# Will this change to a Trainium2 kernel pass its check?

The kernel runs 3 model parts in a row (gptneo, difft, gpt2xl) on the 8 cores of one Trainium2 chip. It is written with Tile and Bass and kept as a source tree under src/, which a build step joins into one file. The check builds it, runs it in the instruction-level simulator with the race detector on, and compares the outputs with a reference. The source before the change passes.

## The change

~~~diff
--- a/src/common/consts.py
+++ b/src/common/consts.py
@@ -4,7 +4,7 @@
 from src.common.stream import Load, landed
 from src.loads import J
 NEG = -1e30
-IDENT, MASK_D, MASK_F, SEL16, ROT, SELX, SEL6, HEADS, SEQ, COLS = 0, 128, 256, 384, 400, 496, 544, 552, 680, 728
+IDENT, MASK_D, MASK_F, SEL16, ROT, SELX, SEL6, SUM, HSEL, COLS = 0, 128, 256, 384, 400, 496, 544, 552, 808, 810
 def table():
     t = np.zeros((128, COLS), np.float32)
     i, j = np.arange(128)[:, None], np.arange(128)[None, :]
@@ -16,8 +16,9 @@
         t[48 + f, ROT + f], t[f, ROT + 48 + f] = -1, 1
         t[2 * f + 1, SELX + f] = 1
     t[:, SEL6 : SEL6 + 6] = i % 6 == np.arange(6)[None, :]
-    t[:, HEADS : HEADS + 128] = i % 2 == j // 64
-    t[:, SEQ : SEQ + 48] = i // 2 == np.arange(48)[None, :]
+    for half in range(2):
+        t[:, SUM + 128 * half : SUM + 128 * half + 128] = (i % 64 == j % 64) & (j // 64 == half)
+        t[:, HSEL + half] = np.arange(128) // 64 == half
     return t
 def loads(k):
     return [Load("cst", k.m.cst[:], k.nc.inline_tensor(table(), name="cst_table")[:, :])]
@@ -27,7 +28,7 @@
     m.sel16 = m.cb[:, SEL16 : SEL16 + 16]
     m.rot = m.cb[:96, ROT : ROT + 96]
     m.selx, m.sel6 = m.cb[:, SELX : SELX + 48], m.cb[:48, SEL6 : SEL6 + 6]
-    m.headsel, m.own_seq = m.cb[:96, HEADS : HEADS + 128], m.cb[:96, SEQ : SEQ + 48]
+    m.sumsel = [m.cb[:, SUM + 128 * half : SUM + 128 * half + 128] for half in range(2)]
 def fill(k):
     k.dve.memset(k.m.ones[:], 1.0)
     k.dve.memset(k.m.eps[:], EPS).then_inc(k.s.cst_v, 1)
@@ -36,6 +37,7 @@
     m, s, dve = k.m, k.s, k.dve
     landed(dve, k, J["cst"])
     dve.tensor_copy(out=m.ident[:], in_=m.cst[:, IDENT : IDENT + 128])
+    dve.tensor_copy(out=m.hsel[:], in_=m.cst[:, HSEL : HSEL + 2])
     dve.tensor_copy(out=m.cb[:], in_=m.cst[:]).then_inc(s.cst_v, 1)
     for eng in (k.pe, k.act, k.pool):
         eng.wait_ge(s.cst_v, 2)
--- a/src/gpt2xl/attn.py
+++ b/src/gpt2xl/attn.py
@@ -1,86 +1,108 @@
 from src.common.ctx import ACT, ALU, AX, BF16, G
 from src.common.stream import landed
-from src.gpt2xl.config import B, E, HP, S, SCALE
+from src.gpt2xl.config import B, E, H, HP, S, SCALE
 from src.gpt2xl.keys import SLOTS
 from src.loads import J
-R = 2 * B
+def heads(k, h):
+    return k.act.copy if h < 2 else k.dve.tensor_copy
 def scores(k, at, n):
     m, s, pe, dve = k.m, k.s, k.pe, k.dve
-    pe.wait_ge(s.q_v, 4)
+    dve.wait_ge(s.in_v, 6)
+    dve.memset(m.ptd[:], 0.0).then_inc(s.xa_v, 1)
+    pe.wait_ge(s.q_v, 6)
     for u in (at["keys", SLOTS - 2], at["keys", SLOTS - 1]):
         pe.wait_ge(s.gfree[u % G], u // G + 1)
+    for sp in range(2):
+        for b in range(B):
+            last = pe.matmul(k.bank[4 + sp][:, b * 8 : b * 8 + 8], m.x_k[:, b * 2 + sp, :], m.qd[:, b, :, :], start=True, stop=True)
+    last.then_inc(s.xa_pe, 1)
+    for eng in (k.act, dve):
+        eng.wait_ge(s.xa_pe, 1)
+    for h in range(H):
+        q = slice(32 * h, 32 * h + 32)
+        for sp in range(2):
+            src = k.bank[4 + sp][q, : B * 8].rearrange("p (b h u) -> p h u b", h=H, u=2)[:, h]
+            last = heads(k, h)(out=m.x_s[q, 2 * sp : 2 * sp + 2, :], in_=src)
+        if h % 2:
+            last.then_inc((s.xa_a, s.xa_v)[h // 2], 1)
+    pe.wait_ge(s.xa_v, 2)
+    pe.wait_ge(s.xa_a, 1)
+    for u in range(4):
+        pe.transpose(k.bank[6][:B, u * S : u * S + S], m.x_s[:, u, :], m.ident[:])
     for hp in range(HP):
-        for b in range(B):
-            col = (hp * B + b) * 2
-            last = pe.matmul(k.bank[4][:, col : col + 2], m.x_k[:, b * HP + hp, :], m.qd[:, hp, b, :], start=True, stop=True)
-    last.then_inc(s.xa_pe, 1)
-    dve.wait_ge(s.xa_pe, 1)
-    dve.tensor_copy(out=m.x_s[:].rearrange("s g r -> s (g r)"), in_=k.bank[4][:, : HP * R]).then_inc(s.xa_v, 1)
-    for hp in range(HP):
-        pe.matmul(k.bank[5][:R, 256 + hp : 257 + hp], m.kd[:, hp, :], m.ones[:, 0:1], start=True, stop=True)
-    pe.wait_ge(s.xa_v, 1)
-    for hp in range(HP):
-        last = pe.transpose(k.bank[5][:R, hp * S : hp * S + S], m.x_s[:, hp, :], m.ident[:])
+        last = pe.matmul(k.bank[4][:B, hp * 2 : hp * 2 + 2], m.kd[:, hp, :], m.hsel[:], start=True, stop=True)
     last.then_inc(s.xa_pe, 1)
 def softmax(k, at, n):
     m, s, act, dve = k.m, k.s, k.act, k.dve
-    past = k.bank[5][:R, : HP * S].rearrange("r (g s) -> r g s", g=HP)
-    me = k.bank[5][:R, 256 : 256 + HP]
+    past = k.bank[6][:B, :].rearrange("b (u h t) -> b h u t", u=4, h=H)
+    me = k.bank[4][:B, :H]
     dve.wait_ge(s.xa_pe, 2)
-    dve.reduce_max(out=m.x_mx[:], in_=past, axis=AX.X).then_inc(s.xa_v, 1)
-    dve.wait_ge(s.xa_v, 2)
+    dve.tensor_reduce(out=m.x_mx[:], in_=past, axis=AX.XY, op=ALU.max).then_inc(s.xa_v, 1)
+    dve.wait_ge(s.xa_v, 3)
     dve.tensor_tensor(out=m.x_m2[:], in0=m.x_mx[:], in1=me, op=ALU.max).then_inc(s.xa_v, 1)
-    dve.wait_ge(s.xa_v, 3)
+    dve.wait_ge(s.xa_v, 4)
     dve.tensor_scalar(out=m.x_nm[:], in0=m.x_m2[:], scalar1=-SCALE, scalar2=None, op0=ALU.mult).then_inc(s.xa_v, 1)
-    dve.wait_ge(s.xa_v, 4)
+    dve.wait_ge(s.xa_v, 5)
     dve.scalar_tensor_tensor(out=m.x_t[:], in0=me, scalar=SCALE, in1=m.x_nm[:], op0=ALU.mult, op1=ALU.add).then_inc(s.xa_v, 1)
     act.wait_ge(s.xa_v, 5)
-    for hp in range(HP):
-        act.activation(
-            out=m.x_p[:, hp, :], in_=past[:, hp, :], func=ACT.Exp, scale=SCALE, bias=m.x_nm[:, hp : hp + 1], accum_out=m.x_r[:, hp : hp + 1]
-        ).then_inc(s.xa_a, 1)
+    for h in range(H):
+        last = act.activation(
+            out=m.x_p[:, :, h, :], in_=past[:, h], func=ACT.Exp, scale=SCALE, bias=m.x_nm[:, h : h + 1], accum_out=m.x_r[:, h : h + 1]
+        )
+    last.then_inc(s.xa_a, 1)
+    act.wait_ge(s.xa_v, 6)
     act.activation(out=m.x_es[:], in_=m.x_t[:], func=ACT.Exp).then_inc(s.xa_a, 1)
     dve.wait_ge(s.xa_a, 3)
     dve.tensor_tensor(out=m.x_den[:], in0=m.x_r[:], in1=m.x_es[:], op=ALU.add).then_inc(s.xa_v, 1)
-    dve.wait_ge(s.xa_v, 6)
+    dve.wait_ge(s.xa_v, 7)
     dve.reciprocal(out=m.x_ri[:], in_=m.x_den[:]).then_inc(s.xa_v, 1)
-    dve.wait_ge(s.xa_v, 7)
+    dve.wait_ge(s.xa_v, 8)
+    ri = m.x_ri[:].unsqueeze(1).unsqueeze(3).to_broadcast([B, 4, H, 32])
+    dve.tensor_tensor(out=m.x_p[:], in0=m.x_p[:], in1=ri, op=ALU.mult).then_inc(s.xa_v, 1)
+    dve.tensor_tensor(out=m.x_psf[:], in0=m.x_es[:], in1=m.x_ri[:], op=ALU.mult).then_inc(s.xa_v, 1)
+    dve.wait_ge(s.xa_v, 10)
+    dve.tensor_copy(out=m.x_psx[:], in_=m.x_psf[:].unsqueeze(2).to_broadcast([B, H, E])).then_inc(s.xa_v, 1)
+def mix(k, at, n):
+    m, s, pe, act, dve = k.m, k.s, k.pe, k.act, k.dve
+    pT = k.bank[5][:].bitcast(BF16)
+    pe.wait_ge(s.xa_v, 9)
+    for u in range(4):
+        pe.transpose(pT[:, u * B : u * B + B], m.x_p[:, u].rearrange("b h t -> b (h t)"), m.identb[:B, :B])
+    pe.wait_ge(s.xa_v, 11)
     for hp in range(HP):
-        dve.tensor_scalar(out=m.x_p[:, hp, :], in0=m.x_p[:, hp, :], scalar1=m.x_ri[:, hp : hp + 1], scalar2=None, op0=ALU.mult).then_inc(s.xa_v, 1)
-    dve.tensor_tensor(out=m.x_psf[:], in0=m.x_es[:], in1=m.x_ri[:], op=ALU.mult).then_inc(s.xa_v, 1)
-def mix(k, at, n):
-    m, s, pe, dve = k.m, k.s, k.pe, k.dve
-    pe.wait_ge(s.xa_v, 10)
-    pT = k.bank[6][:].bitcast(BF16)
-    for hp in range(HP):
-        last = pe.transpose(pT[:, hp * R : hp * R + R], m.x_p[:, hp, :], m.identb[:R, :R])
+        last = pe.transpose(pT[:, (4 + hp) * B : (5 + hp) * B], m.x_psx[:, 2 * hp : 2 * hp + 2, :].rearrange("b h e -> b (h e)"), m.identb[:B, :B])
     last.then_inc(s.xa_pe, 1)
-    dve.wait_ge(s.xa_v, 10)
-    for hp in range(HP):
-        dve.tensor_scalar(out=m.dm[:, hp, :], in0=m.own_seq, scalar1=m.x_psf[:, hp : hp + 1], scalar2=None, op0=ALU.mult).then_inc(s.xa_v, 1)
-    dve.wait_ge(s.xa_pe, 3)
-    dve.tensor_copy(out=m.x_pT[:].rearrange("s g r -> s (g r)"), in_=pT[:, : HP * R]).then_inc(s.xa_v, 1)
+    for eng in (act, dve):
+        eng.wait_ge(s.xa_pe, 3)
+    for h in range(H):
+        q = slice(32 * h, 32 * h + 32)
+        last = heads(k, h)(out=m.ptd[q, :, :, h].rearrange("p b u -> p u b"), in_=pT[q, : 4 * B].rearrange("p (u b) -> p u b", u=4))
+        if h % 2:
+            last.then_inc((s.xa_a, s.xa_v)[h // 2], 1)
+    dve.wait_ge(s.xa_a, 4)
+    dve.tensor_tensor(
+        out=m.x_tv[:], in0=pT[:, 4 * B : 6 * B], in1=m.x_qkv[:, 2 * HP :, :].rearrange("p g b -> p (g b)"), op=ALU.mult
+    ).then_inc(s.xa_v, 1)
     landed(pe, k, J["x_v"])
-    pe.wait_ge(s.xa_v, 13)
-    pe.matmul(k.bank[6][:, : HP * B], m.headsel, m.dm[:].rearrange("r g b -> r (g b)"), start=True, stop=True).then_inc(s.xa_pe, 1)
-    for hp in range(HP):
-        for b in range(B):
-            col = (hp * B + b) * 2
-            last = pe.matmul(k.bank[4][:, col : col + 2], m.x_v[:, b, hp * 128 : hp * 128 + 128], m.x_pT[:, hp, 2 * b : 2 * b + 2], start=True, stop=True)
+    pe.wait_ge(s.xa_a, 4)
+    pe.wait_ge(s.xa_v, 12)
+    for b in range(B):
+        for sp in range(2):
+            rhs = m.ptd[:, b, 2 * sp : 2 * sp + 2, :]
+            last = pe.matmul(k.bank[4][:, b * 8 : b * 8 + 8], m.x_v[:, b * 2 + sp, :], rhs, start=sp == 0, stop=sp == 1)
     last.then_inc(s.xa_pe, 1)
-    dve.wait_ge(s.xa_pe, 4)
-    dve.tensor_tensor(
-        out=m.x_tv[:], in0=k.bank[6][:, : HP * B], in1=m.x_qkv[:, 2 * HP :, :].rearrange("p g b -> p (g b)"), op=ALU.mult
-    ).then_inc(s.xa_v, 1)
-    dve.wait_ge(s.xa_v, 14)
+    for half, (eng, copy, sem) in enumerate(((act, act.copy, s.xa_a), (dve, dve.tensor_copy, s.xa_v))):
+        q = slice(E * half, E * half + E)
+        eng.wait_ge(s.xa_pe, 4)
+        copy(out=m.x_x[q, :, :], in_=k.bank[4][q, : B * 8].rearrange("p (b u h) -> p u h b", u=2, h=H)[:, half]).then_inc(sem, 1)
+    pe.wait_ge(s.xa_a, 5)
+    pe.wait_ge(s.xa_v, 14)
+    for half in range(2):
+        last = pe.matmul(k.bank[6][:, : HP * B], m.sumsel[half], m.x_x[:, half::2, :], start=half == 0, stop=half == 1)
+    last.then_inc(s.xa_pe, 1)
     dve.wait_ge(s.xa_pe, 5)
-    for half in range(2):
-        part = slice(half * E, half * E + E)
-        past = k.bank[4][part, : HP * R].rearrange("p (g b h) -> p g b h", g=HP, h=2)[:, :, :, half]
-        dve.tensor_tensor(
-            out=m.x_mix[part, :, :], in0=past, in1=m.x_tv[part, :].rearrange("p (g b) -> p g b", g=HP), op=ALU.add
-        ).then_inc(s.xa_v, 1)
-    dve.wait_ge(s.xa_v, 16)
+    dve.tensor_tensor(out=m.x_mix[:].rearrange("p g b -> p (g b)"), in0=k.bank[6][:, : HP * B], in1=m.x_tv[:], op=ALU.add).then_inc(s.xa_v, 1)
+    dve.wait_ge(s.xa_v, 15)
     dve.tensor_scalar(
         out=m.x_mix[E:, HP - 1, :], in0=m.x_mix[E:, HP - 1, :], scalar1=m.x_core[E:, 6:7], scalar2=None, op0=ALU.mult
     ).then_inc(s.xa_v, 1)
--- a/src/gpt2xl/blocks.py
+++ b/src/gpt2xl/blocks.py
@@ -19,7 +19,7 @@
     exchange.scatter_rows(k, part, k.m.x_recv[:], rx, exchange.buffer(k, x)[1], A)
     return n
 def oproj(k, at, n):
-    k.pe.wait_ge(k.s.xa_v, 17)
+    k.pe.wait_ge(k.s.xa_v, 16)
     landed(k.pe, k, J["x_wo"])
     return partial(k, n, [k.m.x_mix[:, hp, :] for hp in range(HP)], [k.m.x_wo[:, hp, :] for hp in range(HP)], E["x0"], k.s.a2a_x0)
 def up(k, at, n):
--- a/src/gpt2xl/enter.py
+++ b/src/gpt2xl/enter.py
@@ -51,9 +51,9 @@
         dve.wait_ge(s.gfull[b], (n + half) // G + 1)
         dve.wait_ge(s.in_v, 4 + half)
         ps = k.bank[b][:P, : 8 * B].rearrange("p (c t) -> p c t", c=8)
-        dve.tensor_tensor(out=m.x_ta[:], in0=ps, in1=cols(G_A + 8 * half, 8, B), op=ALU.mult).then_inc(s.gfree[b], 1)
+        dve.tensor_tensor(out=m.x_ta[:P], in0=ps, in1=cols(G_A + 8 * half, 8, B), op=ALU.mult).then_inc(s.gfree[b], 1)
         dve.wait_ge(s.gfree[b], (n + half) // G + 1)
-        dve.tensor_tensor(out=m.x_h[:, half * 8 : half * 8 + 8, :], in0=m.x_ta[:], in1=cols(B_A + 8 * half, 8, B), op=ALU.add).then_inc(s.in_v, 1)
+        dve.tensor_tensor(out=m.x_h[:, half * 8 : half * 8 + 8, :], in0=m.x_ta[:P], in1=cols(B_A + 8 * half, 8, B), op=ALU.add).then_inc(s.in_v, 1)
     b = (n + 2) % G
     dve.wait_ge(s.gfull[b], (n + 2) // G + 1)
     dve.tensor_tensor(
--- a/src/gpt2xl/keys.py
+++ b/src/gpt2xl/keys.py
@@ -1,8 +1,8 @@
 from src.common.ctx import BF16, G
 from src.common.stream import landed
-from src.gpt2xl.config import B, HP
+from src.gpt2xl.config import B
 from src.loads import J
-SLOTS = B * HP // 8
+SLOTS = B * 2 // 8
 def turn(k, at, n, u):
     at["keys", u] = n
     m, s, pe = k.m, k.s, k.pe
--- a/src/gpt2xl/plan.py
+++ b/src/gpt2xl/plan.py
@@ -2,9 +2,8 @@
 from concourse import bass
 from src.common import arena
 from src.common.ctx import BF16, F32
-from src.common.stream import RING, Load
-from src.gpt2xl.config import A, B, C, COLS, D, E, H, HID, HP, LAST, M, P, S, STEP, VECS4
-from src.loads import J
+from src.common.stream import Load
+from src.gpt2xl.config import A, B, C, COLS, D, E, H, HID, HP, LAST, M, P, STEP, VECS4
 def core_table():
     t = np.zeros((8, 128, 8), np.float32)
     for r in range(8):
@@ -13,21 +12,23 @@
         t[r, :, A] = r == 7
     return t.reshape(8 * 128, 8)
 def matrices(k, keys, qkv, out, up, down):
-    arena.row(k, keys, ("x_k", [S, B * HP, 128], BF16))
+    arena.row(k, keys, ("x_k", [128, B * 2, 128], BF16))
     arena.row(k, qkv, ("x_wq", [P, C, COLS], BF16), ("x_wk", [P, C, COLS], BF16), ("x_wv", [P, C, COLS], BF16))
-    arena.row(k, qkv, ("x_v", [S, B, H * E], BF16))
+    arena.row(k, qkv, ("x_v", [128, B * 2, 128], BF16))
     arena.row(k, up, ("x_up", [P, C, HID], BF16))
     arena.row(k, down, ("x_dn", [128, M, D], BF16))
     return arena.row(k, out, ("x_wo", [128, HP, D], BF16), ("yrow", [80, 2048], BF16))
 def work(k, at):
+    at = arena.row(k, at, ("xo", [16, 1536], BF16))
+    arena.row(k, at, ("ptd", [128, B, 4, H], BF16))
     return arena.row(
         k, at,
-        ("x3n", [128, D], BF16), ("xo", [16, 1536], BF16), ("x_h", [P, C, B], BF16), ("x_bn", [128, 4, 6], F32), ("x_mv", [128, 2], F32),
-        ("x_ln", [128, 1], F32), ("x_rs", [128, 1], F32), ("x_ta", [P, 8, B], F32), ("x_own", [P, C, A], F32), ("x_qkv", [128, 6, B], F32),
-        ("qd", [128, HP, B, 2], BF16), ("kd", [128, HP, B * 2], F32), ("x_s", [S, HP, B * 2], F32), ("x_p", [96, HP, S], BF16),
-        ("x_pT", [S, HP, 96], BF16), ("dm", [96, HP, B], BF16), ("x_mx", [96, HP], F32), ("x_m2", [96, HP], F32), ("x_nm", [96, HP], F32),
-        ("x_r", [96, HP], F32), ("x_t", [96, HP], F32), ("x_es", [96, HP], F32), ("x_den", [96, HP], F32), ("x_ri", [96, HP], F32),
-        ("x_psf", [96, HP], F32), ("x_tv", [128, HP * B], F32), ("x_mix", [128, HP, B], BF16), ("x_h2", [P, 8, C, A], BF16),
+        ("x_ta", [128, 8, B], F32), ("x3n", [128, D], BF16), ("x_h", [P, C, B], BF16), ("x_bn", [128, 4, 6], F32), ("x_mv", [128, 2], F32),
+        ("x_ln", [128, 1], F32), ("x_rs", [128, 1], F32), ("x_own", [P, C, A], F32), ("x_qkv", [128, 6, B], F32),
+        ("qd", [128, B, H, 2], BF16), ("kd", [128, HP, B], F32), ("x_s", [128, 4, B], F32), ("x_p", [B, 4, H, 32], BF16),
+        ("x_psx", [B, H, E], BF16), ("x_x", [128, H, B], BF16), ("x_mx", [B, H], F32), ("x_m2", [B, H], F32), ("x_nm", [B, H], F32),
+        ("x_r", [B, H], F32), ("x_t", [B, H], F32), ("x_es", [B, H], F32), ("x_den", [B, H], F32), ("x_ri", [B, H], F32),
+        ("x_psf", [B, H], F32), ("x_tv", [128, HP * B], F32), ("x_mix", [128, HP, B], BF16), ("x_h2", [P, 8, C, A], BF16),
         ("x_pre", [128, M, B], F32), ("x_hid", [128, M, B], BF16), ("y2T", [P, C, A], BF16),
     )
 def small(k):
@@ -41,28 +42,23 @@
         Load("x_b_up", m.vrow4[6:VECS4, :], vec("b_up")[: HID - LAST].rearrange("(c p) -> c p", p=128)),
         Load("x_b_last", m.vrow5[:], vec("b_up")[HID - LAST :].rearrange("(c p) -> c p", c=1)),
     ]
-def past(k, name):
-    dst = k.nc.dram_tensor(f"past_{name}", [S, B, H * E], BF16)
-    setattr(k, f"past_{name}", dst)
-    src = k.ins[f"gpt2xl_{name}_past"].rearrange("b h s e -> s b h e")
-    head = lambda h: src[:, :, bass.ds(k.pid * 3 + h, 1), :].rearrange("s b h e -> s b (h e)")
-    return [Load(f"{name}{h}", dst[:, :, h * E : h * E + E], head(h)) for h in range(H)]
-def copied(k, name):
-    return [(k.s.ld[J[f"{name}{h}"] % RING], 16 * (J[f"{name}{h}"] // RING + 1)) for h in range(H)]
-def past_loads(k):
-    return [*past(k, "k"), *past(k, "v")]
+def cache(k, name, dst, gate):
+    src = k.ins[f"gpt2xl_{name}_past"][:, bass.ds(k.pid * 3, H), :, :].rearrange("b h (t u) e -> (h t) b (u e)", u=4)
+    return [Load(f"x_{name}", dst.rearrange("p (b u) e -> p b (u e)", u=2), src, gate)]
+def tall(name, dst, src, gate):
+    return [Load(name, dst[:96], src[:96], gate), Load(name + "_4", dst[96:], src[96:], gate)]
 def rows(k, name):
     return k.ins["gpt2xl_w_" + name].rearrange("(c p) n -> p c n", p=P)
 def qkv_loads(k, gate):
-    return [Load("x_w" + n, getattr(k.m, "x_w" + n)[:], rows(k, n)[:, :, bass.ds(k.pid * STEP, COLS)], gate) for n in "qkv"]
+    return [ld for n in "qkv" for ld in tall("x_w" + n, getattr(k.m, "x_w" + n)[:], rows(k, n)[:, :, bass.ds(k.pid * STEP, COLS)], gate)]
 def out_load(k, gate):
     return [Load("x_wo", k.m.x_wo[:], k.ins["gpt2xl_w_o"][bass.ds(k.pid * STEP, COLS), :].rearrange("(c p) n -> p c n", p=128), gate)]
 def key_load(k, gate):
-    return [Load("x_k", k.m.x_k[:].rearrange("s b e -> s (b e)"), k.past_k[:, :, :].rearrange("s b e -> s (b e)"), gate + copied(k, "k"))]
+    return cache(k, "k", k.m.x_k[:], gate)
 def value_load(k, gate):
-    return [Load("x_v", k.m.x_v[:].rearrange("s b e -> s (b e)"), k.past_v[:, :, :].rearrange("s b e -> s (b e)"), gate + copied(k, "v"))]
+    return cache(k, "v", k.m.x_v[:], gate)
 def up_load(k, gate):
-    return [Load("x_up", k.m.x_up[:], rows(k, "up"), gate)]
+    return tall("x_up", k.m.x_up[:], rows(k, "up"), gate)
 def down_loads(k, gate):
     down = k.ins["gpt2xl_w_down"]
     return [
--- a/src/gpt2xl/qkv.py
+++ b/src/gpt2xl/qkv.py
@@ -23,10 +23,9 @@
     dve.wait_ge(s.gfree[b], n // G + 1)
     dve.wait_ge(s.q_v, 1)
     for half in range(2):
-        part = slice(half * E, half * E + E)
-        dve.tensor_copy(out=m.qd[part, :, :, half], in_=m.x_qkv[part, 0:HP, :]).then_inc(s.q_v, 1)
-    dve.wait_ge(s.q_v, 3)
-    key = m.x_qkv[:, HP : 2 * HP, :].unsqueeze(3).to_broadcast([128, HP, B, 2])
-    dve.tensor_tensor(out=m.kd[:].rearrange("p g (b h) -> p g b h", h=2), in0=m.qd[:], in1=key, op=ALU.mult).then_inc(s.q_v, 1)
+        for par in range(HP):
+            dst = m.qd[half * E : half * E + E, :, par::2, half].rearrange("p b g -> p g b")
+            dve.tensor_copy(out=dst, in_=m.x_qkv[par * E : par * E + E, 0:HP, :]).then_inc(s.q_v, 1)
+    dve.tensor_tensor(out=m.kd[:], in0=m.x_qkv[:, 0:HP, :], in1=m.x_qkv[:, HP : 2 * HP, :], op=ALU.mult).then_inc(s.q_v, 1)
     return n + 1
 
--- a/src/layout.py
+++ b/src/layout.py
@@ -15,7 +15,7 @@
     k.base = (k.nc.sbuf_usable_end - k.nc.sbuf_bytes_remaining + 31) // 32 * 32
     part = arena.row(
         k, 0,
-        ("cb", [128, consts.COLS], BF16), ("ident", [128, 128], F32), ("ones", [128, 128], F32), ("eps", [128, 1], F32),
+        ("cb", [128, consts.COLS], BF16), ("ident", [128, 128], F32), ("hsel", [128, 2], F32), ("ones", [128, 128], F32), ("eps", [128, 1], F32),
         ("vc1", [128, neo.VECS], F32), ("vc2", [128, dif.VECS], F32), ("vc3", [xl.P, xl.VECS], F32), ("vc4", [128, xl.VECS4], F32), ("vc5", [xl.LAST, 1], F32),
         ("lamc", [dif.E, 4], F32), ("lamp", [dif.E, 2], F32), ("lame", [128, 2], F32), ("cutv", [128, 2], F32),
         ("x_core", [128, 8], F32), ("selown", [128, xl.A], BF16), ("x3", [128, xl.D], BF16),
--- a/src/loads.py
+++ b/src/loads.py
@@ -3,10 +3,9 @@
     "x2", "wo",
     "d_g_a", "d_g_m", "lam", "x_core", "x_g_a", "x_b_a", "x_b_o", "x_g_m", "x_b_m", "x_b_down", "x_b_q", "x_b_k", "x_b_v", "x_b_up", "x_b_last",
     "x3", "up0", "up1", "x4", "dn0", "dn1",
-    "cos0", "cos1", "sin0", "sin1", "g_h", "d_wq", "d_wk", "d_wv", "d_wo", "x_wq", "x_wk", "x_wv",
-    "k0", "k1", "k2", "k3", "v0", "v1", "v2", "v3",
+    "cos0", "cos1", "sin0", "sin1", "g_h", "d_wq", "d_wk", "d_wv", "d_wo", "x_wq", "x_wq_4", "x_wk", "x_wk_4", "x_wv", "x_wv_4",
     "d_gate", "d_up", "d_dn",
-    "x_wo", "x_k", "x_v", "x_up", "x_dn", "x_dl",
+    "x_wo", "x_k", "x_v", "x_up", "x_up_4", "x_dn", "x_dl",
 )
 J = {name: j for j, name in enumerate(ORDER)}
 
--- a/src/schedule.py
+++ b/src/schedule.py
@@ -68,7 +68,7 @@
     up, down = (lambda g, j: (ffn.up, g, j)), (lambda g, u: (ffn.down, g, u))
     n = go(
         k, at, n, (attn.scores, 4), (attn.weights, 4), (attn.mix, 4), up(0, 0), (oproj.tile, 4), (load, dplan.attention_loads, ("o", 4)),
-        (load, xplan.qkv_loads, ("o", 4)), (load, lambda k: xplan.past_loads(k)), up(0, 1), up(0, 2), (exchange.attn_fold, 1), up(0, 3),
+        (load, xplan.qkv_loads, ("o", 4)), up(0, 1), up(0, 2), (exchange.attn_fold, 1), up(0, 3),
         (exchange.attn_norm, 1, True), down(0, 0), down(0, 1), (exchange.attn_fold, 2), down(0, 2), down(0, 3), (exchange.attn_norm, 2, True),
         *(down(0, u) for u in range(4, 8)),
     )
--- a/src/sections.py
+++ b/src/sections.py
@@ -1,3 +1,4 @@
+from concourse import mybir
 from src.common import arena
 from src.common.ctx import BF16
 TOKENS = ((640, 2048), (512, 1536), (48, 1600))
@@ -15,6 +16,9 @@
         eng.nop().then_inc(s.fin, 1)
 def store(k):
     o, sp = k.outs, k.sp
+    with k.tc.manual_schedule(engines={mybir.EngineType.SP}):
+        _stores(k, o, sp)
+def _stores(k, o, sp):
     for out, src, tiles in ((o[0], k.y0s, 5), (o[1], k.y1s, 4)):
         for t in range(tiles):
             rows = out[t * 128 : t * 128 + 128, :].rearrange("(s a) d -> s a d", s=8)
~~~

## Review

Nothing has been read yet apart from the change itself. The change rewrites the attention of src/gpt2xl and moves tiles in the plan. This read asks what the last lines of src/schedule.py emit for the attention of gpt2xl, and which slots stand between its steps.

~~~text
$ cat -n src/schedule.py | sed -n '80,114p'
80	    return go(
81	        k, at, n, (dqkv.heads, 0, q), (dqkv.heads, 0, kk), (dqkv.turn, 0, q), (dqkv.values, 0), (dqkv.turn, 0, kk), up(2, 0), (own.fetch,),
82	        (dattn.scores, 0), (dattn.weights, 0), up(2, 1), (dattn.turn, 0), up(2, 2), (own.fetch,), (dattn.mix, 0), up(2, 3),
83	        (load, dplan.gate_loads, ("up", 2)), (dattn.out, 0), down(2, 0), (doproj.tile, 0), (dex.enter_fold, 1), down(2, 1),
84	        (dex.enter_norm, 1, True), down(2, 2), down(2, 3), (load, dplan.down_load, ("dn", 2)), (load, xplan.out_load, ("do", 0)),
85	    )
86	def difft(k, at, n):
87	    q, kk = 0, 1
88	    up, down = (lambda g, c: (dffn.up, g, c)), (lambda g, u: (dffn.down, g, u))
89	    n = go(
90	        k, at, n, (dex.attn_fold, 0), (dex.attn_norm, 0, True), (dqkv.heads, 1, q), (dqkv.heads, 1, kk), (dqkv.turn, 1, q), (dex.enter_fold, 2),
91	        (dqkv.values, 1), (dqkv.turn, 1, kk), (dex.enter_norm, 2, False), (dattn.scores, 1), up(0, 0), (dattn.weights, 1), (dattn.turn, 1),
92	        (own.fetch,), (dattn.scores, 2), up(0, 1), (own.fetch,), (dattn.mix, 1), (dattn.weights, 2), up(0, 2), (dattn.out, 1), (doproj.tile, 1),
93	        (dattn.turn, 2), up(0, 3), (own.fetch,), (dattn.mix, 2), down(0, 0), down(0, 1), down(0, 2), (dattn.out, 2), (doproj.tile, 2),
94	    )
95	    n = go(
96	        k, at, n, (dqkv.heads, 2, q), (dqkv.heads, 2, kk), (dqkv.turn, 2, q), (dqkv.values, 2), (dqkv.turn, 2, kk), (dex.fold_out, 0), (xenter.send,),
97	        (dattn.scores, 3), (rows.publish, 0, k.m.y0T[:], E["d2"], k.y0s[:, :, :]), (dattn.weights, 3), (dattn.turn, 3), (dattn.mix, 3),
98	        (dex.attn_fold, 1), (dattn.out, 3), (doproj.tile, 3), (load, xplan.key_load, ("do", 3)), (dex.attn_norm, 1, False), (xenter.norm, False),
99	        (xenter.pick,), (xqkv.project,), (load, xplan.value_load, ("xq",)), (dex.attn_fold, 2), (dex.attn_norm, 2, False),
100	        *((xkeys.turn, u) for u in range(12)),
101	    )
102	    n = go(
103	        k, at, n, up(1, 0), (xattn.scores,), up(1, 1), (xattn.softmax,), up(1, 2), up(1, 3), (xattn.mix,), down(1, 0), (xblocks.oproj,),
104	        (rows.arrived, 0), down(1, 1), down(1, 2), (xex.attn_out,), *(down(1, u) for u in range(3, 6)), *(up(2, c) for c in range(4)),
105	    )
106	    end = [(k.s.gfree[at["gu", 2, 3] % G], at["gu", 2, 3] // G + 1)]
107	    return go(
108	        k, at, n, (load, lambda k: xplan.up_load(k, end)), (dex.fold_out, 1), down(2, 0), down(2, 1), down(2, 2), (load, xplan.down_loads, ("gd", 2)),
109	    )
110	def gpt2xl(k, at, n):
111	    go(
112	        k, at, n, (xblocks.up,), (dex.fold_out, 2), (rows.publish, 1, k.m.y1T[:], E["e2"], k.y1s[:, :, :]), (xblocks.down,), (rows.arrived, 1),
113	        (xex.fold_out,), (rows.publish, 2, k.m.y2T[:], E["x1"], k.y2s[:, :, :]), (rows.arrived, 2),
114	    )
~~~

Lines 99 to 103 of src/schedule.py put xqkv.project, twelve xkeys.turn slots, up(1, 0), xattn.scores, up(1, 1), xattn.softmax and xattn.mix in that order. This read asks what src/gpt2xl/qkv.py increments on q_v and what it writes into x_qkv.

~~~text
$ cat -n src/gpt2xl/qkv.py | sed -n '1,31p'
1	from src.common.ctx import ALU, G
2	from src.common.stream import landed
3	from src.gpt2xl.config import B, B_QKV, C, E, HP
4	from src.loads import J
5	def project(k, at, n):
6	    at["xq",] = n
7	    m, s, pe, dve = k.m, k.s, k.pe, k.dve
8	    b = n % G
9	    pe.wait_ge(s.in_v, 6)
10	    pe.wait_ge(s.gfree[b], n // G)
11	    for part, w in enumerate((m.x_wq, m.x_wk, m.x_wv)):
12	        landed(pe, k, J["x_w" + "qkv"[part]])
13	        for hp in range(HP):
14	            col = (part * HP + hp) * B
15	            for c in range(C):
16	                last = pe.matmul(k.bank[b][:, col : col + B], w[:, c, hp * 128 : hp * 128 + 128], m.x_h[:, c, :], start=c == 0, stop=c == C - 1)
17	    last.then_inc(s.gfull[b], 1)
18	    dve.wait_ge(s.gfull[b], n // G + 1)
19	    bias = m.vc4[:, B_QKV : B_QKV + 6].unsqueeze(2).to_broadcast([128, 6, B])
20	    dve.tensor_tensor(
21	        out=m.x_qkv[:], in0=k.bank[b][:, : 6 * B].rearrange("p (m t) -> p m t", m=6), in1=bias, op=ALU.add
22	    ).then_inc(s.gfree[b], 1)
23	    dve.wait_ge(s.gfree[b], n // G + 1)
24	    dve.wait_ge(s.q_v, 1)
25	    for half in range(2):
26	        part = slice(half * E, half * E + E)
27	        dve.tensor_copy(out=m.qd[part, :, :, half], in_=m.x_qkv[part, 0:HP, :]).then_inc(s.q_v, 1)
28	    dve.wait_ge(s.q_v, 3)
29	    key = m.x_qkv[:, HP : 2 * HP, :].unsqueeze(3).to_broadcast([128, HP, B, 2])
30	    dve.tensor_tensor(out=m.kd[:].rearrange("p g (b h) -> p g b h", h=2), in0=m.qd[:], in1=key, op=ALU.mult).then_inc(s.q_v, 1)
31	    return n + 1
~~~

The order of the gpt2xl attention steps is known from src/schedule.py lines 99 to 103. This read asks what src/gpt2xl/enter.py writes to xo and x_ta and how in_v is counted, since the new scores waits for in_v at 6.

~~~text
$ cat -n src/gpt2xl/enter.py | sed -n '1,62p'
1	from src.common import exchange, own, rows
2	from src.common.ctx import ACT, ALU, G
3	from src.gpt2xl.config import A, B, B_A, B_O, C, D, G_A, P
4	from src.order import E
5	def send(k, at, n):
6	    m, s = k.m, k.s
7	    n = rows.turn(k, n, m.y1T[:, :, :16], (s.ex_v, own.DVE * (E["e0"] + 1)), m.xo)
8	    rows.complete(k.pool, k, n - 1)
9	    k.pool.remote_dma_broadcast_einops(m.x3[:, :1536], m.xo[:], s.ag_x, s.txx, repeat="R p f -> S (R p) f")
10	    return n
11	def norm(k, at, n, load):
12	    m, s, dve, act = k.m, k.s, k.dve, k.act
13	    dve.memset(m.qd[:], 0.0).then_inc(s.q_v, 1)
14	    dve.wait_ge(s.ag_x, exchange.SENDERS)
15	    dve.tensor_copy(out=m.x3[:, 1536:], in_=m.x3[:, :64]).then_inc(s.in_v, 1)
16	    for j in range(4):
17	        if j == 3:
18	            dve.wait_ge(s.in_v, 1)
19	        last = dve.bn_stats(out=m.x_bn[:, j, :], in_=m.x3[:, j * 400 : j * 400 + 400])
20	    last.then_inc(s.in_v, 1)
21	    dve.wait_ge(s.in_v, 2)
22	    dve.bn_aggr(out=m.x_mv[:], in_=m.x_bn[:]).then_inc(s.in_v, 1)
23	    if load:
24	        act.preload_act_table_set(own.TABLE)
25	    act.wait_ge(s.in_v, 3)
26	    act.activation(out=m.x_ln[:], in_=m.x_mv[:, 1:2], func=ACT.Ln, bias=m.eps[:, 0:1]).then_inc(s.in_a, 1)
27	    act.wait_ge(s.in_a, 1)
28	    act.activation(out=m.x_rs[:], in_=m.x_ln[:], func=ACT.Exp, scale=-0.5).then_inc(s.in_a, 1)
29	    dve.wait_ge(s.in_a, 2)
30	    dve.tensor_scalar(
31	        out=m.x3n[:], in0=m.x3[:], scalar1=m.x_mv[:, 0:1], scalar2=m.x_rs[:, 0:1], op0=ALU.subtract, op1=ALU.mult
32	    ).then_inc(s.in_v, 1)
33	def pick(k, at, n):
34	    m, s, pe, dve = k.m, k.s, k.pe, k.dve
35	    pe.wait_ge(s.in_v, 4)
36	    for half in range(2):
37	        b = (n + half) % G
38	        pe.wait_ge(s.gfree[b], (n + half) // G)
39	        for j in range(8):
40	            c = half * 8 + j
41	            last = pe.matmul(k.bank[b][:P, j * B : j * B + B], m.x3n[:, c * P : c * P + P], m.selx, start=True, stop=True)
42	        last.then_inc(s.gfull[b], 1)
43	    b = (n + 2) % G
44	    pe.wait_ge(s.gfree[b], (n + 2) // G)
45	    for c in range(C):
46	        last = pe.matmul(k.bank[b][:P, c * A : c * A + A], m.x3[:, c * P : c * P + P], m.selown[:], start=True, stop=True)
47	    last.then_inc(s.gfull[b], 1)
48	    cols = lambda first, n, w: m.vc3[:, first : first + n].unsqueeze(2).to_broadcast([P, n, w])
49	    for half in range(2):
50	        b = (n + half) % G
51	        dve.wait_ge(s.gfull[b], (n + half) // G + 1)
52	        dve.wait_ge(s.in_v, 4 + half)
53	        ps = k.bank[b][:P, : 8 * B].rearrange("p (c t) -> p c t", c=8)
54	        dve.tensor_tensor(out=m.x_ta[:], in0=ps, in1=cols(G_A + 8 * half, 8, B), op=ALU.mult).then_inc(s.gfree[b], 1)
55	        dve.wait_ge(s.gfree[b], (n + half) // G + 1)
56	        dve.tensor_tensor(out=m.x_h[:, half * 8 : half * 8 + 8, :], in0=m.x_ta[:], in1=cols(B_A + 8 * half, 8, B), op=ALU.add).then_inc(s.in_v, 1)
57	    b = (n + 2) % G
58	    dve.wait_ge(s.gfull[b], (n + 2) // G + 1)
59	    dve.tensor_tensor(
60	        out=m.x_own[:], in0=k.bank[b][:P, : C * A].rearrange("p (c t) -> p c t", c=C), in1=cols(B_O, C, A), op=ALU.add
61	    ).then_inc(s.gfree[b], 1)
62	    return n + 3
~~~

The lines read show project waiting on x_wq, x_wk and x_wv, while the change splits these into a 96-row load and a _4 load. This asks which waits on landed or ld exist in the whole of src.

~~~text
$ grep -rnE 'landed\(|\.ld\[|s\.ld|RING|J\[' src
src/gptneo/own_in.py:9:            landed(pe, k, J[f"own{t}"])
src/gptneo/norm_in.py:8:    landed(dve, k, J[f"x{t}"])
src/gptneo/ffn.py:18:        landed(pe, k, J["up0"])
src/gptneo/ffn.py:19:        landed(pe, k, J["up1"])
src/gptneo/ffn.py:49:            landed(pe, k, J["dn0"])
src/gptneo/ffn.py:50:            landed(pe, k, J["dn1"])
src/gptneo/qkv.py:9:        landed(pe, k, J[("wq", "wk")[part]])
src/gptneo/qkv.py:43:        landed(pe, k, J["wv"])
src/gptneo/oproj.py:16:        landed(pe, k, J["wo"])
src/common/stream.py:1:RING = 12
src/common/stream.py:8:        if j >= RING:
src/common/stream.py:9:            k.sp.wait_ge(k.s.ld[j % RING], 16 * (j // RING))
src/common/stream.py:12:        k.sp.dma_start(out=ld.dst, in_=ld.src).then_inc(k.s.ld[j % RING], 16)
src/common/stream.py:13:def landed(eng, k, j):
src/common/stream.py:14:    eng.wait_ge(k.s.ld[j % RING], 16 * (j // RING + 1))
src/common/consts.py:37:    landed(dve, k, J["cst"])
src/common/consts.py:42:    columns(k, 0, m.vrow0[:], [J["g_a"], J["b_a"]], m.vc1[:, :32])
src/common/consts.py:47:    x = lambda *names: [J["x_" + v] for v in names]
src/common/consts.py:49:        None, (m.vrow1, [J[v] for v in ("b_o", "g_m", "b_m", "b_down", "b_up")], m.vc1[:, 32:]), (m.vrow2, [J["d_g_a"], J["d_g_m"]], m.vc2[:]),
src/common/consts.py:50:        (m.lamr, [J["lam"]], m.lamc[:]), (m.vrow3, x("g_a", "b_a", "b_o", "g_m", "b_m", "b_down"), m.vc3[:]),
src/common/consts.py:55:    landed(k.dve, k, J["x_core"])
src/common/consts.py:62:        landed(k.pe, k, j)
src/common/sems.py:2:from src.common.stream import RING
src/common/sems.py:28:    k.s.ld = [k.tc.alloc_semaphore(f"ld{j}") for j in range(RING)]
src/difft/ffn.py:18:            landed(pe, k, J["d_gate"])
src/difft/ffn.py:19:            landed(pe, k, J["d_up"])
src/difft/ffn.py:49:            landed(pe, k, J["d_dn"])
src/difft/qkv.py:17:        landed(pe, k, J[("d_wq", "d_wk")[part]])
src/difft/qkv.py:48:        landed(pe, k, J["d_wv"])
src/difft/prep.py:23:        landed(pe, k, J[name])
src/difft/prep.py:32:    landed(dve, k, J["g_h"])
src/difft/oproj.py:17:        landed(pe, k, J["d_wo"])
src/gpt2xl/attn.py:63:    landed(pe, k, J["x_v"])
src/gpt2xl/plan.py:5:from src.common.stream import RING, Load
src/gpt2xl/plan.py:51:    return [(k.s.ld[J[f"{name}{h}"] % RING], 16 * (J[f"{name}{h}"] // RING + 1)) for h in range(H)]
src/gpt2xl/qkv.py:12:        landed(pe, k, J["x_w" + "qkv"[part]])
src/gpt2xl/blocks.py:23:    landed(k.pe, k, J["x_wo"])
src/gpt2xl/blocks.py:30:    landed(pe, k, J["x_up"])
src/gpt2xl/blocks.py:55:        landed(k.pe, k, J[name])
src/gpt2xl/keys.py:10:        landed(pe, k, J["x_k"])
~~~

The lines read show landed waiting on one load's semaphore at its own count, src/common/stream.py lines 13 to 14. The reads so far did not show what the race detector takes as order between two loads on one queue. This asks which lines of the docs speak of queue order, first-in first-out, or of the race detector and DMA completion.

~~~text
$ grep -rnE 'FIFO|in order|race|same queue|out of order|complet' docs
(library or docs, not printed)
~~~

This read asks how src/gpt2xl/blocks.py waits for x_up and x_dn, now that x_up comes as two loads, and who waits on xa_v there.

~~~text
$ cat -n src/gpt2xl/blocks.py | sed -n '1,58p'
1	from src.common import exchange, rows
2	from src.common.ctx import ACT, ALU, G
3	from src.common.stream import landed
4	from src.gpt2xl.config import A, B, B_UP, BLOCK, C, D, HP, LAST, M
5	from src.loads import J
6	from src.order import E
7	def partial(k, n, lhs, weights, x, rx):
8	    s, pe = k.s, k.pe
9	    part, after = exchange.buffer(k, x)[0][:B, 0, :D], exchange.free(k, x)
10	    for cb in range(D // BLOCK):
11	        b = (n + cb) % G
12	        pe.wait_ge(s.gfree[b], (n + cb) // G)
13	        for c, (part_lhs, w) in enumerate(zip(lhs, weights)):
14	            last = pe.matmul(k.bank[b][:B, :BLOCK], part_lhs, w[:, cb * BLOCK : cb * BLOCK + BLOCK], start=c == 0, stop=c == len(lhs) - 1)
15	        last.then_inc(s.gfull[b], 1)
16	        rows.evacuate(k, n + cb, part[:, cb * BLOCK : cb * BLOCK + BLOCK], BLOCK, after)
17	    n += D // BLOCK
18	    rows.complete(k.pool, k, n - 1)
19	    exchange.scatter_rows(k, part, k.m.x_recv[:], rx, exchange.buffer(k, x)[1], A)
20	    return n
21	def oproj(k, at, n):
22	    k.pe.wait_ge(k.s.xa_v, 17)
23	    landed(k.pe, k, J["x_wo"])
24	    return partial(k, n, [k.m.x_mix[:, hp, :] for hp in range(HP)], [k.m.x_wo[:, hp, :] for hp in range(HP)], E["x0"], k.s.a2a_x0)
25	def up(k, at, n):
26	    m, s, pe, act, dve = k.m, k.s, k.pe, k.act, k.dve
27	    b = n % G
28	    act.preload_act_table_set("gelu_apprx_tanh_and_others")
29	    pe.wait_ge(s.ag_g, 16)
30	    landed(pe, k, J["x_up"])
31	    pe.wait_ge(s.gfree[b], n // G)
32	    for c2 in range(M):
33	        w = 128 if c2 < M - 1 else LAST
34	        out = k.bank[b][:w, c2 * B : c2 * B + B].rearrange("p (r t) -> p r t", r=8)
35	        for c in range(C):
36	            last = pe.matmul(out, m.x_up[:, c, c2 * 128 : c2 * 128 + w], m.x_h2[:, :, c, :], start=c == 0, stop=c == C - 1)
37	    last.then_inc(s.gfull[b], 1)
38	    dve.wait_ge(s.gfull[b], n // G + 1)
39	    full = M - 1
40	    dve.tensor_tensor(
41	        out=m.x_pre[:, :full, :], in0=k.bank[b][:, : full * B].rearrange("p (m t) -> p m t", m=full),
42	        in1=m.vc4[:, B_UP : B_UP + full].unsqueeze(2).to_broadcast([128, full, B]), op=ALU.add,
43	    ).then_inc(s.f_v, 1)
44	    dve.tensor_scalar(
45	        out=m.x_pre[:LAST, full, :], in0=k.bank[b][:LAST, full * B : M * B], scalar1=m.vc5[:, 0:1], scalar2=None, op0=ALU.add
46	    ).then_inc(s.gfree[b], 1)
47	    act.wait_ge(s.f_v, 1)
48	    act.activation(out=m.x_hid[:, :full, :], in_=m.x_pre[:, :full, :], func=ACT.Gelu_apprx_tanh).then_inc(s.f_a, 1)
49	    act.wait_ge(s.gfree[b], n // G + 1)
50	    act.activation(out=m.x_hid[:LAST, full, :], in_=m.x_pre[:LAST, full, :], func=ACT.Gelu_apprx_tanh).then_inc(s.f_a, 1)
51	    return n + 1
52	def down(k, at, n):
53	    k.pe.wait_ge(k.s.f_a, 2)
54	    for name in ("x_dn", "x_dl"):
55	        landed(k.pe, k, J[name])
56	    m = k.m
57	    height = [128] * (M - 1) + [LAST]
58	    return partial(k, n, [m.x_hid[:h, c, :] for c, h in enumerate(height)], [m.x_dn[:h, c, :] for c, h in enumerate(height)], E["x1"], k.s.a2a_x1)
~~~

The grep over src showed no landed for x_wq_4, x_wk_4, x_wv_4 or x_up_4. The hazard here is reads of _4 rows. This asks what in lib decides DMA order.

~~~text
$ grep -rnE 'race.?detect|RaceDetect|happens.?before|vector.?clock|FIFO|same queue' lib/concourse
(library or docs, not printed)
~~~

The lines read do not show how Tile and the final stores are bound to the engines. This read asks what src/sections.py wraps around the kernel and whether its section leaves order to written semaphores.

~~~text
$ cat -n src/sections.py | sed -n '1,22p'
1	from src.common import arena
2	from src.common.ctx import BF16
3	TOKENS = ((640, 2048), (512, 1536), (48, 1600))
4	def section(k):
5	    s = k.s
6	    k.y0s, k.y1s, k.y2s = (k.nc.dram_tensor(f"y{i}s", [8, rows // 8, width], BF16) for i, (rows, width) in enumerate(TOKENS))
7	    done = {(y, 1): [t[:, :, :]] for y, t in ((s.y0, k.y0s), (s.y1, k.y1s), (s.y2, k.y2s))}
8	    done[s.fin, 4] = arena.everything(k)
9	    return k.tc.tile_critical(name="layers", done=done)
10	def finish(k):
11	    s = k.s
12	    for sem, uses in ((s.tx0, 7), (s.tx1, 7), (s.txh0, 5), (s.txh1, 5), (s.txy, 3), (s.txx, 1)):
13	        k.pool.wait_ge(sem, 16 * uses)
14	    for eng in (k.pe, k.act, k.dve, k.pool):
15	        eng.nop().then_inc(s.fin, 1)
16	def store(k):
17	    o, sp = k.outs, k.sp
18	    for out, src, tiles in ((o[0], k.y0s, 5), (o[1], k.y1s, 4)):
19	        for t in range(tiles):
20	            rows = out[t * 128 : t * 128 + 128, :].rearrange("(s a) d -> s a d", s=8)
21	            sp.dma_start(out=rows, in_=src[:, t * 16 : t * 16 + 16, :], max_dma_last_dim=2048)
22	    sp.dma_start(out=o[2].rearrange("(s a) d -> s a d", s=8), in_=k.y2s[:, :, :])
~~~

The lines of race_detector.pyi that the lib grep showed hold no rule on DMA order. This asks what the docs and Tile page say on DMA completion order and the waits inside tile_critical.

~~~text
$ grep -rnE 'DMA.*(order|overtak|race)|(order|overtak|race).*DMA|tile_critical' docs/trainium-docs/programming-models
(library or docs, not printed)
~~~

The docs grep showed that inside a tile_critical body Tile puts no waits between one instruction and another (02-tile.md line 118). The lib grep pointed to race_detector.pyi as the detector's stub. This asks which of its lines speak of DMA, queues, rings or descriptors, so that the order of two loads on one engine's queue can be judged.

~~~text
$ grep -rnE '[Dd][Mm][Aa]|queue|ring |descriptor' lib/concourse/race_detector.pyi
(library or docs, not printed)
~~~

The stub grep pointed to race_detector.pyi lines 125 to 141 on rings. This asks what lines 108 to 185 say a landed DMA proves of other DMAs.

~~~text
$ cat -n lib/concourse/race_detector.pyi | sed -n '108,187p'
(library or docs, not printed)
~~~

In lines 125 to 141 of race_detector.pyi the completion of a DMA covers accesses up to its own position on each listed ring, writes only with proves_earlier_writes; x_up_4 follows x_up. The lines read show PE waiting for d_gate and d_up through landed at src/difft/ffn.py lines 18 and 19. This read asks whether these waits stand on PE in the up slots that come before project, so that loads after x_wv_4 are known landed there.

~~~text
$ cat -n src/difft/ffn.py | sed -n '8,58p'
8	def up(k, at, n, g, c2):
9	    at["gu", g, c2] = n
10	    m, s, pe, act, dve = k.m, k.s, k.pe, k.act, k.dve
11	    h = hT(k, g)
12	    nt = len(GROUPS[g])
13	    w = nt * 128
14	    b, sg = n % G, (m.sg0, m.sg1)[c2 % 2]
15	    if c2 == 0:
16	        pe.wait_ge(getattr(s, f"ag_f{g}"), 16)
17	        if g == 0:
18	            landed(pe, k, J["d_gate"])
19	            landed(pe, k, J["d_up"])
20	    pe.wait_ge(s.gfree[b], n // G)
21	    for i, weights in enumerate((m.d_gate, m.d_up)):
22	        out = k.bank[b][:, i * w : i * w + w].rearrange("p (r t) -> p r t", r=8)
23	        for c in range(C):
24	            last = pe.matmul(out, weights[:, c, c2 * 128 : c2 * 128 + 128], h[:, :, c, :], start=c == 0, stop=c == C - 1)
25	    last.then_inc(s.gfull[b], 1)
26	    act.wait_ge(s.gfull[b], n // G + 1)
27	    if c2 >= 2:
28	        sg_2 = at["gu", g, c2 - 2]
29	        act.wait_ge(s.gfree[sg_2 % G], sg_2 // G + 1)
30	    act.activation(out=sg[:, :w], in_=k.bank[b][:, :w], func=ACT.Silu).then_inc(s.sg_a, 1)
31	    dve.wait_ge(s.sg_a, M * g + c2 + 1)
32	    if c2 == 0:
33	        read = at["gd", g - 1] if g else at["dn", 2]
34	        dve.wait_ge(s.gfull[read % G], read // G + 1)
35	    dve.tensor_tensor(
36	        out=m.hid[:, c2, :nt, :].rearrange("p t (r a) -> p r t a", a=A), in0=sg[:, :w].rearrange("p (r t a) -> p r t a", r=8, a=A),
37	        in1=k.bank[b][:, w : 2 * w].rearrange("p (r t a) -> p r t a", r=8, a=A), op=ALU.mult,
38	    ).then_inc(s.gfree[b], 1)
39	    return n + 1
40	def down(k, at, n, g, u):
41	    m, s, pe = k.m, k.s, k.pe
42	    i, cb = u // 3, u % 3
43	    nup = at["gu", g, M - 1]
44	    part, after = exchange.buffer(k, E[f"e{g}"])[0], exchange.free(k, E[f"e{g}"])
45	    b = n % G
46	    if i == 0 and cb == 0:
47	        pe.wait_ge(s.gfree[nup % G], nup // G + 1)
48	        if g == 0:
49	            landed(pe, k, J["d_dn"])
50	    pe.wait_ge(s.gfree[b], n // G)
51	    for c in range(M):
52	        last = pe.matmul(k.bank[b][:], m.hid[:, c, i, :], m.d_dn[:, c, cb * 512 : cb * 512 + 512], start=c == 0, stop=c == M - 1)
53	    last.then_inc(s.gfull[b], 1)
54	    rows.evacuate(k, n, part[:, i, cb * 512 : cb * 512 + 512], 512, after)
55	    at["gd", g] = n
56	    if u == 3 * len(GROUPS[g]) - 1:
57	        send(k, g, E[f"e{g}"], n, getattr(s, f"a2a_e{g}"))
58	    return n + 1
~~~

The lines read show x_up_4 after x_up in the load order and xblocks.up waiting on x_up. This asks whether the changed kernel meets the unordered load x_up_4 as a race.

## Verdict

1. The change reshapes gpt2xl attention, moves its work tiles and splits x_wq, x_wk, x_wv and x_up into rows 0-95 and a "_4" load of rows 96-99.
2. Before, landed (stream.py 13-14) on one name covered all 100 rows. The grep of landed over src shows no wait for a "_4" name, and the change adds none.
3. race_detector.pyi 133-136: a DMA's completion covers accesses up to its own position on each listed ring, writes only with proves_earlier_writes. x_wv_4 precedes d_gate and d_up, for which PE waits (difft/ffn.py 18-19) before project, so the QKV rows are likely covered.
4. x_up_4 follows x_up. blocks.py 29-30 waits for ag_g and x_up, then line 36 reads all 100 rows; x_dn and x_dl, issued later, are waited for only in down (54-55). Inside the tile_critical body Tile puts no waits between one instruction and another. This weighs most and likely fires.
5. Memory: ptd shares x_ta's bytes; the wait for in_v 6 covers enter.py 56.
6. PSUM: PE waits for xa_v 2 and xa_a 1 before reusing bank 4.
7. Counts: q_v reaches 6, xa_v 16, as awaited.
8. Open: total SBUF size and accepted operand shapes, neither printed; weighed below step 4.

Forecast: data race.

## The check

~~~text
tile_stack_gptneo_difft_gpt2xl.py: 40 modules, 1713 lines
E   concourse.bass_interp.WorkerRaceCondition: Worker process crashed during simulation: 1 (exit code 1), 2 (exit code 1), 3 (exit code 1), 4 (exit code 1), 6 (exit code 1), 7 (exit code 1), 8 (exit code 1)
E   Worker 1 raised bass_rust.RaceCondition: Single-core race (core 0)
E   READ(timed_kernel/x_up_217) without proper synchronization with prior op WRITE(timed_kernel/x_up_217) that updates ld3 to 96, but this READ only waited on ld3 >= 64. The prior op is SDMA packets on HWDGE queue of SP (qSPDynamicHW) engines 0,1,2,3 (#63 on engine 0).
E   Prior Instruction I-4495 :  SP DMACopy wait:S[gfree0]>=40 out=[dt.bfloat16@timed_kernel/x_up_217_set+1228800:[[12800, 4], [800, 16], [1, 800]]] in=[dt.bfloat16@gpt2xl_w_up_set+76800:[[800, 4], [80000, 16], [1, 800]]] queue=qSPDynamicHW mode=Copy oob_is_err=True cce_op=AluOpType.bypass single_packet=False ant_dge_precooked=True  update:S[ld3]+=16 layer=timed_kernel
E   Current Instruction I-4562 :  PE Matmult wait:S[gfree0]>=40 out=[dt.float32@bank0_set:[[512, 128], [1, 48]]] in=[dt.bfloat16@timed_kernel/x_h2_249_set:[[768, 100], [96, 8], [1, 6]], dt.bfloat16@timed_kernel/x_up_217_set:[[12800, 100], [1, 128]]] start_tensor_calc=True stop_tensor_calc=False tile_size=(128, 128) tile_position=(0, 0)  layer=timed_kernel
E   Prior WRITE AP: PhysicalAccessPattern(ap=[[12800, 4], [800, 16], [1, 800]], offset=1228800, dtype=dt.bfloat16, dynamic_ap_info=None, memref='timed_kernel/x_up_217', memsetref='timed_kernel/x_up_217_set', shape_register=None, bass_ap=None)
E   Current READ AP: PhysicalAccessPattern(ap=[[12800, 100], [1, 128]], offset=0, dtype=dt.bfloat16, dynamic_ap_info=None, memref='timed_kernel/x_up_217', memsetref='timed_kernel/x_up_217_set', shape_register=None, bass_ap=None)
E   Shadow view of prior WRITE:2303
E   Shadow view of current READ:2313
E   Prior Instruction Traceback:
E     File "test_sim_stack_gptneo_difft_gpt2xl.py", line 1161, in test_tile_stack_gptneo_difft_gpt2xl
E       _rtest()
E     File "test_sim_stack_gptneo_difft_gpt2xl.py", line 867, in test_tile_stack_gptneo_difft_gpt2xl
E       _ret = tile_stack_gptneo_difft_gpt2xl_kernel(tc, ins, outs)
E     File "src/main.py:9, in tile_stack_gptneo_difft_gpt2xl_kernel
E       schedule__run(common_ctx__Ctx(tc, ins, outs))
E     File "src/schedule.py:28, in schedule__run
E       n = schedule__difft(k, at, n)
E     File "src/schedule.py:107, in schedule__difft
E       return schedule__go(
E     File "src/schedule.py:34, in schedule__go
E       after = step(k, at, n, *args)
E     File "src/schedule.py:38, in schedule__load
E       common_stream__issue(k, loads__J, make(k, *([(k.s.gfull[at[j] % common_ctx__G], at[j] // common_ctx__G + 1)] for j in slots)))
E     File "src/common/stream.py:12, in common_stream__issue
E       k.sp.dma_start(out=ld.dst, in_=ld.src).then_inc(k.s.ld[j % common_stream__RING], 16)
E   Current Instruction Traceback:
E     File "test_sim_stack_gptneo_difft_gpt2xl.py", line 1161, in test_tile_stack_gptneo_difft_gpt2xl
E       _rtest()
E     File "test_sim_stack_gptneo_difft_gpt2xl.py", line 867, in test_tile_stack_gptneo_difft_gpt2xl
E       _ret = tile_stack_gptneo_difft_gpt2xl_kernel(tc, ins, outs)
E     File "src/main.py:9, in tile_stack_gptneo_difft_gpt2xl_kernel
E       schedule__run(common_ctx__Ctx(tc, ins, outs))
E     File "src/schedule.py:29, in schedule__run
E       schedule__gpt2xl(k, at, n)
E     File "src/schedule.py:111, in schedule__gpt2xl
E       schedule__go(
E     File "src/schedule.py:34, in schedule__go
E       after = step(k, at, n, *args)
E     File "src/gpt2xl/blocks.py:36, in gpt2xl_blocks__up
E       last = pe.matmul(out, m.x_up[:, c, c2 * 128 : c2 * 128 + w], m.x_h2[:, :, c, :], start=c == 0, stop=c == gpt2xl_config__C - 1)
E   caused by RuntimeError: in instruction I-4562: OpDebugInfo(OpDebugInfoData { op_name: None, tensorizer_id: None, filename: Some("tile_stack_gptneo_difft_gpt2xl.py"), lineno: Some(1157), bass_funcname: Some("gpt2xl_blocks__up"), kernel_name: Some("test_tile_stack_gptneo_difft_gpt2xl:timed_kernel"), 
E   (The other workers' errors are in this exception's `raised`, and on stderr.)
1 failed
~~~

## Finding the cause

The race detector names x_up rows 96 to 99, written by SP with ld3 to 96 and read by PE at src/gpt2xl/blocks.py line 36 with ld3 known to 64. This asks whether a wait for x_up_4 on PE cures that race and whether the outputs then match.

The message names a read of x_up by PE (I-4562, src/gpt2xl/blocks.py line 36) without order after the SP write I-4495, whose increment takes ld3 to 96, while PE had waited on ld3 to 64. tall in the changed src/gpt2xl/plan.py splits x_up into rows 0 to 95 and the load x_up_4 of rows 96 to 99. In the new src/loads.py x_up_4 is entry 63, so 63 % 12 = 3 and 16 * (63 // 12 + 1) = 96. Line 30 of blocks.py waits for x_up alone, entry 62, on ld2; that wait does not cover the later x_up_4. PE then reads 100 partitions. The line of the change that set it off is tall in up_load.

~~~diff
--- a/src/gpt2xl/blocks.py
+++ b/src/gpt2xl/blocks.py
@@ -28,6 +28,7 @@
     act.preload_act_table_set("gelu_apprx_tanh_and_others")
     pe.wait_ge(s.ag_g, 16)
     landed(pe, k, J["x_up"])
+    landed(pe, k, J["x_up_4"])
     pe.wait_ge(s.gfree[b], n // G)
     for c2 in range(M):
         w = 128 if c2 < M - 1 else LAST
~~~

The race on x_up should go away, since PE then waits for ld3 to reach 96 before line 36 of the old numbering. The check likely passes, with the QKV _4 rows likely ordered by the later d_gate and d_up loads on the same rings, on which PE waits before project.

~~~text
tile_stack_gptneo_difft_gpt2xl.py: 40 modules, 1714 lines
E   concourse.bass_interp.WorkerRaceCondition: Worker process crashed during simulation: 1 (exit code 1), 2 (exit code 1), 3 (exit code 1), 4 (exit code 1), 5 (exit code 1), 6 (exit code 1), 7 (exit code 1), 8 (exit code 1)
E   Worker 1 raised bass_rust.SemaphoreRace: Pool (I-5123) clears semaphore 190:ld7 from 80 to 0 but is not ordered after these increments of it, which may then land after it:
E     SP (I-1632) (incremented it to 80)
E   (The other workers' errors are in this exception's `raised`, and on stderr.)
1 failed
~~~

The race on x_up is gone from the output, so the wait for x_up_4 answered it; the outputs were not compared, since Pool's clear of ld7 from 80 met an increment without order. This asks whether waits for the QKV _4 loads in src/gpt2xl/qkv.py order that increment before the clear.

The message names ld7, cleared by Pool from 80 to 0 without order after the SP increment I-1632 to 80. In the new src/loads.py x_wv_4 is entry 55: 55 % 12 = 7 and 16 * (55 // 12 + 1) = 80. tall in qkv_loads of src/gpt2xl/plan.py adds this load, and src/gpt2xl/qkv.py line 12 waits for x_wq, x_wk and x_wv alone. The ring wait of src/common/stream.py line 9 would need an entry 67, but the list ends at 65. x_up_4 (63) and x_dl (65) make SP wait for x_wq_4 (51) and x_wk_4 (53), but nothing does so for x_wv_4. Later loads on the rings likely proved its bytes, not its increment. The line that set it off is tall in qkv_loads.

~~~diff
--- a/src/gpt2xl/qkv.py
+++ b/src/gpt2xl/qkv.py
@@ -10,6 +10,7 @@
     pe.wait_ge(s.gfree[b], n // G)
     for part, w in enumerate((m.x_wq, m.x_wk, m.x_wv)):
         landed(pe, k, J["x_w" + "qkv"[part]])
+        landed(pe, k, J["x_w" + "qkv"[part] + "_4"])
         for hp in range(HP):
             col = (part * HP + hp) * B
             for c in range(C):
~~~

PE then waits for ld3, ld5 and ld7 at 80 in project, and PE's later increment of fin likely orders the x_wv_4 increment before Pool's clear. The semaphore race on ld7 should go away and the check likely passes, outputs included.

~~~text
tile_stack_gptneo_difft_gpt2xl.py: 40 modules, 1715 lines
Relative error of output 0 in the simulator: 4.188e-03
Relative error of output 1 in the simulator: 6.013e-03
Relative error of output 2 in the simulator: 7.322e-03
1 passed
~~~

The fix was run again with one part left out at a time (lines of the changed kernel):
- src/gpt2xl/blocks.py:31: needed; without it: E   concourse.bass_interp.WorkerRaceCondition: Worker process crashed during simulation: 2 (exit code 1), 4 (exit code 1), 6 (exit code 1), 7 (exit code 1), 8 (exit code 1)
- src/gpt2xl/qkv.py:13: needed; without it: E   concourse.bass_interp.WorkerRaceCondition: Worker process crashed during simulation: 1 (exit code 1), 2 (exit code 1), 3 (exit code 1), 4 (exit code 1), 5 (exit code 1), 6 (exit code 1), 7 (exit c

## Why

In src/gpt2xl/plan.py, tall splits x_up, x_wq, x_wk and x_wv into rows 0 to 95 and a "_4" load. In src/gpt2xl/blocks.py, up waited for x_up but not x_up_4, and the first run named PE's read at line 36 against SP's write taking ld3 to 96. Waits for all four "_4" loads passed; the runs do not isolate those for x_wq_4 and x_wk_4.

The first try slipped in taking the later d_gate and d_up loads as enough for x_wv_4: Pool's clear of ld7 was not ordered after that load's increment to 80.

Here the kernel failed while x_up_4 or x_wv_4 had no PE wait, and both passing versions had PE wait for each load of x_wq, x_wk, x_wv and x_up before the matmuls reading it.

Read before the verdict: src/schedule.py:80-114, src/gpt2xl/qkv.py:1-31, src/gpt2xl/enter.py:1-62, src/gpt2xl/blocks.py:1-58, src/sections.py:1-22, lib/concourse/race_detector.pyi:108-187, src/difft/ffn.py:8-58.
